# Will this change to a Trainium2 kernel pass its check?

The kernel runs 3 model parts in a row (sdxl, openelm, qwen317) on the 8 cores of one Trainium2 chip. It is written with Tile and Bass and kept as a source tree under src/, which a build step joins into one file. The check builds it, runs it in the instruction-level simulator with the race detector on, and compares the outputs with a reference. The source before the change passes.

## The change

~~~diff
--- a/src/sdxl/attn.py
+++ b/src/sdxl/attn.py
@@ -53,7 +53,6 @@
     def mix(self, i):
         s, t, m = self.s, self.s.k.t, SLOTS[i]
         heads = range(2 * i, 2 * i + m // 64)
-        warm(s, 2, 3, 1)
         for hd in heads:
             s.pe.wait(*self.put[hd])
         mp = s.k.pair[2 + i // 2][:, i % 2, 0:256]
@@ -79,10 +78,11 @@
             warm(s, 1 + u % 2, 3, 1)
             heads.normalize(u - 1)
             heads.turn(u - 2)
-            if u in (5, 9):
-                heads.mix(u // 4 - 1)
+            if u == 6:
+                heads.mix(0)
         heads.normalize(9)
         heads.turn(8)
+        heads.mix(1)
         heads.turn(9)
         heads.mix(2)
         s.finished(s.pe, *(t[n] for n in ("qT", "kTo", "kTr", "vo", "vr", "P", "PT", "ident")))
--- a/src/sdxl/ln1.py
+++ b/src/sdxl/ln1.py
@@ -25,7 +25,7 @@
     k, t, pe, act, dve = s.k, s.k.t, s.pe, s.act, s.dve
     banks = [k.pair[0][:, 0, :], k.pair[0][:, 1, :], k.pair[1][:, 0, :]]
     views = [b.bitcast(BF16).rearrange("p (k n) -> p k n", k=4) for b in banks]
-    turned = {}
+    turned, ready = {}, {}
     for j in range(2):
         pe.wait(dve, normed[j])
         for kk in range(10):
@@ -37,11 +37,11 @@
         g, b = (vec(k, name, 5 * (kk % 2) + kk // 2) for name in ("sdxl_g_a", "sdxl_b_a"))
         if kk < 4:
             act.wait(pe, turned[kk // 4])
-            act.did(act.eng.activation(out, src, Act.Identity, bias=b, scale=g))
+            ready[kk] = act, act.did(act.eng.activation(out, src, Act.Identity, bias=b, scale=g))
         else:
             dve.wait(pe, turned[kk // 4])
-            dve.did(dve.eng.tensor_scalar(out=out, in0=src, scalar1=g, scalar2=b, op0=Alu.mult, op1=Alu.add))
-    return act.n, dve.n
+            ready[kk] = dve, dve.did(dve.eng.tensor_scalar(out=out, in0=src, scalar1=g, scalar2=b, op0=Alu.mult, op1=Alu.add))
+    return {kk: ready[kk] for kk in (4, 0, 5, 6, 1, 7, 2, 8, 3, 9)}
 def run(s):
     t, st = s.k.t, s.k.t["st1"]
     s.act.eng.preload_act_table_set("natural_log_exp_and_others")
--- a/src/sdxl/qkv.py
+++ b/src/sdxl/qkv.py
@@ -5,10 +5,11 @@
 from src.sdxl import ln1
 SLOTS = (128, 128, 64)
 BANKS = dict(k=(4, 5, 6), v=(7, 0), q=(1, 2, 3))
-def products(s, q, m, n, lhs, rhs):
+def products(s, q, m, n, lhs, rhs, ready):
     ps = s.k.pair[q // 2][0:m, q % 2, 0:n]
-    for kk in range(10):
-        inst = s.pe.eng.matmul(ps, lhs(kk), rhs(kk), start=kk == 0, stop=kk == 9)
+    for i, (kk, count) in enumerate(ready.items()):
+        s.pe.wait(*count)
+        inst = s.pe.eng.matmul(ps, lhs(kk), rhs(kk), start=i == 0, stop=i == 9)
     return ps, s.pe.did(inst)
 def put(s, lane, n, out, ps, scale=1.0):
     lane.wait(s.pe, n)
@@ -21,23 +22,21 @@
         pe, act, dve, pool = s.pe, s.act, s.dve, s.pool
         s.finished(pool, t["kTo"])
         pool.did(pool.eng.memset(t["kTo"][64:128, 2, :], 0.0))
-        a, d = ln1.run(s)
-        warm(s, 4, 3, 0)
-        pe.wait(act, a)
-        pe.wait(dve, d)
+        ready = ln1.run(s)
+        warm(s, 2, 3, 0)
         hT = lambda kk: t["hT"][:, kk, :]
         for i, m in enumerate(SLOTS):
-            ps, n = products(s, BANKS["k"][i], m, 256, lambda kk: t["s_wk"][:, kk, 128 * i:128 * i + m], hT)
+            ps, n = products(s, BANKS["k"][i], m, 256, lambda kk: t["s_wk"][:, kk, 128 * i:128 * i + m], hT, ready)
             put(s, (act, dve, act)[i], n, t["kTo"][0:m, i, :], ps)
         s.ready(act, act.n, t["kTo"])
         s.ready(dve, dve.n, t["kTo"])
         for j in range(2):
-            ps, n = products(s, BANKS["v"][j], 128, 320, lambda kk: t["hT"][:, kk, 128 * j:128 * j + 128], lambda kk: t["s_wv"][:, kk, :])
+            ps, n = products(s, BANKS["v"][j], 128, 320, lambda kk: t["hT"][:, kk, 128 * j:128 * j + 128], lambda kk: t["s_wv"][:, kk, :], ready)
             put(s, (dve, act)[j], n, t["vo"][:, j, :], ps)
         s.ready(act, act.n, t["vo"])
         s.ready(dve, dve.n, t["vo"])
         for i, m in enumerate(SLOTS):
-            ps, n = products(s, BANKS["q"][i], m, 256, lambda kk: t["s_wq"][:, kk, 128 * i:128 * i + m], hT)
+            ps, n = products(s, BANKS["q"][i], m, 256, lambda kk: t["s_wq"][:, kk, 128 * i:128 * i + m], hT, ready)
             put(s, (dve, act, dve)[i], n, t["qT"][0:m, i, :], ps, 0.125)
         s.finished(pe, *(t[n] for n in ("s_wq", "s_wk", "s_wv", "hT", "xn0", "xn1", "ident", "vstage0")))
         s.finished(act, *(t[n] for n in ("qT", "hT", "junk", "st1", "vecs0", "epsc", "x1")), *k.pair)
--- a/src/sdxl/rows.py
+++ b/src/sdxl/rows.py
@@ -1,7 +1,8 @@
 from src.common.consts import turn_vectors
 from src.common.fold import halves, layer_norm, project, start_from, turn
 from src.common.order import section
-from src.sdxl import cross, cross_kv
+from src.common.warm import warm
+from src.sdxl import cross
 def keep(s, pair):
     return s.dve.did(s.dve.eng.tensor_copy(halves(s.k.t["resid"][:]), pair[:, :, 0:320]))
 def norm(s, n, i, xn, out):
@@ -13,6 +14,7 @@
     with section(k, "rows") as s:
         copy = turn_vectors(s, 1, k.pair[3][:, 1, :])
         parts = lambda i: 64 if i % 3 == 2 else 128
+        warm(s, 6, 3, 0)
         start_from(s, k.pair[0], t["xr"], t["ident"], t["rows6"][:, 0, :])
         n = project(s, k.pair[0], lambda i: t["mixR"][0:parts(i), i % 3, 64 * (i // 3):64 * (i // 3) + 64],
                     lambda i: t["s_wo"][0:parts(i), i, :], range(12), first=False)
~~~

## Review

The diff moves heads.mix calls and drops a warm call inside mix in src/sdxl/attn.py, so the PSUM banks used by turn, mix and warm matter. Starting from that hunk: which banks do scores, turn and mix write, and which waits guard them?

~~~text
$ cat -n src/sdxl/attn.py | sed -n '1,80p'
1	from src.common.arena import BF16
2	from src.common.consts import make_pairs
3	from src.common.exchange import send
4	from src.common.kernel import Act, Alu, AX
5	from src.common.order import section
6	from src.common.warm import warm
7	from src.sdxl.qkv import SLOTS
8	class Heads:
9	    def __init__(self, s):
10	        self.s = s
11	        self.exp, self.norm, self.turned, self.put = {}, {}, {}, {}
12	    def cols(self, u):
13	        st = self.s.k.t["st2"]
14	        return st[:, 3 * u:3 * u + 1], st[:, 3 * u + 1:3 * u + 2], st[:, 3 * u + 2:3 * u + 3]
15	    def scores(self, u):
16	        s, t = self.s, self.s.k.t
17	        hd, j = u // 2, u % 2
18	        i, rows = hd // 2, slice(64 * (hd % 2), 64 * (hd % 2) + 64)
19	        ps, (nmax, tot, _) = s.k.pair[0][:, u % 2, :], self.cols(u)
20	        if u > 1:
21	            s.pe.wait(*self.exp[u - 2])
22	        for half, keys in enumerate((t["kTo"], t["kTr"])):
23	            inst = s.pe.eng.matmul(ps[:, 256 * half:256 * half + 256], t["qT"][rows, i, 128 * j:128 * j + 128], keys[rows, i, :], start=True, stop=True)
24	        s.dve.wait(s.pe, s.pe.did(inst))
25	        n = s.dve.did(s.dve.eng.tensor_reduce(out=nmax, in_=ps, axis=AX.X, op=Alu.max, negate=True))
26	        s.act.wait(s.dve, n)
27	        if u >= 4:
28	            s.act.wait(s.pe, self.turned[u - 4])
29	        self.exp[u] = (s.act, s.act.did(s.act.eng.activation(t["P"][:, u % 4, :], ps, Act.Exp, bias=nmax, accum_out=tot)))
30	    def normalize(self, u):
31	        s, dve = self.s, self.s.dve
32	        _, tot, inv = self.cols(u)
33	        P = s.k.t["P"][:, u % 4, :]
34	        dve.wait(*self.exp[u])
35	        dve.wait(dve, dve.did(dve.eng.reciprocal(inv, tot)))
36	        self.norm[u] = dve.did(dve.eng.tensor_scalar(out=P, in0=P, scalar1=inv, scalar2=None, op0=Alu.mult))
37	    def turn(self, u):
38	        s, t, hd, j = self.s, self.s.k.t, u // 2, u % 2
39	        pt = s.k.pair[1][:, hd % 2, :].bitcast(BF16).rearrange("p (k n) -> p k n", k=4)
40	        s.pe.wait(s.dve, self.norm[u])
41	        if hd >= 2:
42	            s.pe.wait(*self.put[hd - 2])
43	        for kt in range(4):
44	            inst = s.pe.eng.transpose(pt[:, kt, 128 * j:128 * j + 128], t["P"][:, u % 4, 128 * kt:128 * kt + 128], t["ident"][:, :])
45	        self.turned[u] = s.pe.did(inst)
46	        if j:
47	            lane = s.dve if hd % 2 else s.act
48	            lane.wait(s.pe, self.turned[u])
49	            if hd >= 2:
50	                lane.wait(s.pe, self.mixed)
51	            out = t["PT"][:, hd % 2]
52	            self.put[hd] = (lane, lane.did(lane.eng.tensor_copy(out, pt) if hd % 2 else lane.eng.copy(out, pt)))
53	    def mix(self, i):
54	        s, t, m = self.s, self.s.k.t, SLOTS[i]
55	        heads = range(2 * i, 2 * i + m // 64)
56	        warm(s, 2, 3, 1)
57	        for hd in heads:
58	            s.pe.wait(*self.put[hd])
59	        mp = s.k.pair[2 + i // 2][:, i % 2, 0:256]
60	        for kt in range(4):
61	            v = (t["vo"], t["vr"])[kt // 2][:, kt % 2, :]
62	            for hd in heads:
63	                p = 64 * (hd % 2)
64	                inst = s.pe.eng.matmul(mp[p:p + 64, :], v[:, 64 * hd:64 * hd + 64], t["PT"][:, hd % 2, kt, :], start=kt == 0, stop=kt == 3)
65	        self.mixed = s.pe.did(inst)
66	        s.act.wait(s.pe, self.mixed)
67	        s.act.did(s.act.eng.copy(t["mixS"][0:m, :, i, :], mp[0:m, :].rearrange("p (r u) -> p r u", u=32)))
68	def run(k):
69	    t = k.t
70	    with section(k, "attn") as s:
71	        make_pairs(s)
72	        heads = Heads(s)
73	        heads.scores(0)
74	        heads.scores(1)
75	        warm(s, 8, 3, 1)
76	        heads.normalize(0)
77	        for u in range(2, 10):
78	            heads.scores(u)
79	            warm(s, 1 + u % 2, 3, 1)
80	            heads.normalize(u - 1)
~~~

Line 59 of src/sdxl/attn.py puts mix(2) in pair[3] half 0, the place the warm call added to src/sdxl/rows.py likely writes; at lines 41-42 PE waits for put before it writes a half of pair[1] again, and lines 48-50 order the copy into PT after turned and mixed. The sources import section from src/common/order.py: what do wait, did, ready, finished and section make an engine wait for?

~~~text
$ cat -n src/common/order.py | sed -n '1,75p'
1	from contextlib import contextmanager
2	class Lane:
3	    def __init__(self, name, eng, sem):
4	        self.name, self.eng, self.sem = name, eng, sem
5	        self.start()
6	    def start(self):
7	        self.n, self.seen = 0, {}
8	    def did(self, inst):
9	        inst.then_inc(self.sem, 1)
10	        self.n += 1
11	        return self.n
12	    def wait(self, lane, n=None):
13	        n = lane.n if n is None else n
14	        if self.seen.get(lane.name, 0) < n:
15	            self.eng.wait_ge(lane.sem, n)
16	            self.seen[lane.name] = n
17	class Section:
18	    def __init__(self, k, done):
19	        self.k, self.done, self.last = k, done, []
20	        self.pe, self.act, self.dve, self.pool = (k.lanes[n] for n in ("pe", "act", "dve", "pool"))
21	        for lane in k.lanes.values():
22	            lane.start()
23	    def ready(self, lane, n, *tensors):
24	        self.done.setdefault((lane.sem, n), []).extend(t[:] for t in tensors)
25	    def finished(self, lane, *tensors):
26	        self.last.append((lane, tensors))
27	    def close(self):
28	        for lane, tensors in self.last:
29	            self.ready(lane, lane.n, *tensors)
30	@contextmanager
31	def section(k, name):
32	    done = {}
33	    with k.tc.tile_critical(name=name, done=done):
34	        s = Section(k, done)
35	        yield s
36	        s.close()
~~~

Lines 12-16 of src/common/order.py show that wait asks for at least count n and is skipped if an equal or higher count was waited for; lines 23-29 tie tensors to counts. From the ready dictionary in the diff: which counts do the hT writers in src/sdxl/ln1.py take, and in which banks do their sources lie?

~~~text
$ cat -n src/sdxl/ln1.py | sed -n '1,75p'
1	from src.common.arena import BF16
2	from src.common.consts import turn_vectors, vec
3	from src.common.fold import EPS_LN
4	from src.common.kernel import Act, Alu
5	from src.common.warm import warm
6	def stats_dve(s, x, st, bn):
7	    dve = s.dve
8	    for i in range(4):
9	        n = dve.did(dve.eng.bn_stats(out=bn[:, i, :], in_=x[:, 320 * i:320 * i + 320]))
10	    dve.wait(dve, n)
11	    return dve.did(dve.eng.bn_aggr(out=st[:, 0:2], in_=bn))
12	def stats_act(s, x, st, junk):
13	    act = s.act
14	    act.wait(act, act.did(act.eng.activation(junk[:, :], x[:, :], Act.Copy, accum_out=st[:, 2:3])))
15	    act.wait(act, act.did(act.eng.activation(st[:, 0:1], st[:, 2:3], Act.Copy, scale=-1.0 / 1280)))
16	    return act.did(act.eng.activation(junk[:, :], x[:, :], Act.Square, bias=st[:, 0:1], accum_out=st[:, 1:2]))
17	def normalize(s, x, xn, st, by_act, n):
18	    act, dve = s.act, s.dve
19	    r = st[:, 3:4]
20	    act.wait(act if by_act else dve, n)
21	    act.wait(act, act.did(act.eng.activation(r, st[:, 1:2], Act.Ln, scale=1.0 / 1280 if by_act else 1.0, bias=s.k.eps[EPS_LN])))
22	    dve.wait(act, act.did(act.eng.activation(r, r, Act.Exp, scale=-0.5)))
23	    return dve.did(dve.eng.tensor_scalar(out=xn[:, :], in0=x[:, :], scalar1=st[:, 0:1], scalar2=r, op0=Alu.add if by_act else Alu.subtract, op1=Alu.mult))
24	def turn(s, normed):
25	    k, t, pe, act, dve = s.k, s.k.t, s.pe, s.act, s.dve
26	    banks = [k.pair[0][:, 0, :], k.pair[0][:, 1, :], k.pair[1][:, 0, :]]
27	    views = [b.bitcast(BF16).rearrange("p (k n) -> p k n", k=4) for b in banks]
28	    turned = {}
29	    for j in range(2):
30	        pe.wait(dve, normed[j])
31	        for kk in range(10):
32	            inst = pe.eng.transpose(views[kk // 4][:, kk % 4, 128 * j:128 * j + 128], t[f"xn{j}"][:, 256 * (kk // 2) + kk % 2:256 * (kk // 2) + 256:2], t["ident"][:, :])
33	            if kk % 4 == 3 or kk == 9:
34	                turned[kk // 4] = pe.did(inst)
35	    for kk in range(10):
36	        out, src = t["hT"][:, kk, :], views[kk // 4][:, kk % 4, :]
37	        g, b = (vec(k, name, 5 * (kk % 2) + kk // 2) for name in ("sdxl_g_a", "sdxl_b_a"))
38	        if kk < 4:
39	            act.wait(pe, turned[kk // 4])
40	            act.did(act.eng.activation(out, src, Act.Identity, bias=b, scale=g))
41	        else:
42	            dve.wait(pe, turned[kk // 4])
43	            dve.did(dve.eng.tensor_scalar(out=out, in0=src, scalar1=g, scalar2=b, op0=Alu.mult, op1=Alu.add))
44	    return act.n, dve.n
45	def run(s):
46	    t, st = s.k.t, s.k.t["st1"]
47	    s.act.eng.preload_act_table_set("natural_log_exp_and_others")
48	    copy = turn_vectors(s, 0, s.k.pair[3][:, 1, :])
49	    warm(s, 10, 3, 0)
50	    a = stats_dve(s, t["x0"], st[:, 0:4], st[:, 16:40].rearrange("p (a b) -> p a b", b=6))
51	    b = stats_act(s, t["x1"], st[:, 4:8], t["junk"])
52	    normed = [normalize(s, t["x0"], t["xn0"], st[:, 0:4], False, a)]
53	    s.dve.wait(s.dve, copy())
54	    normed.append(normalize(s, t["x1"], t["xn1"], st[:, 4:8], True, b))
55	    return turn(s, normed)
~~~

The diff drops the cross_kv import from src/sdxl/rows.py and adds a warm call: does the rest of that file use cross_kv, and what follows the warm call on pair[3]?

~~~text
$ cat -n src/sdxl/rows.py | sed -n '1,60p'
1	from src.common.consts import turn_vectors
2	from src.common.fold import halves, layer_norm, project, start_from, turn
3	from src.common.order import section
4	from src.sdxl import cross, cross_kv
5	def keep(s, pair):
6	    return s.dve.did(s.dve.eng.tensor_copy(halves(s.k.t["resid"][:]), pair[:, :, 0:320]))
7	def norm(s, n, i, xn, out):
8	    k, t = s.k, s.k.t
9	    n = layer_norm(s, k.pair[0], n, t["norm4"][:, 2 * i, :], t["norm4"][:, 2 * i + 1, :], t["xg"], xn, t["stl"], k.pair[1][:, 0, :], (3, 0))
10	    return turn(s, xn, n, out, k.pair[1][:, 1, :]), keep(s, k.pair[0])
11	def run(k):
12	    t = k.t
13	    with section(k, "rows") as s:
14	        copy = turn_vectors(s, 1, k.pair[3][:, 1, :])
15	        parts = lambda i: 64 if i % 3 == 2 else 128
16	        start_from(s, k.pair[0], t["xr"], t["ident"], t["rows6"][:, 0, :])
17	        n = project(s, k.pair[0], lambda i: t["mixR"][0:parts(i), i % 3, 64 * (i // 3):64 * (i // 3) + 64],
18	                    lambda i: t["s_wo"][0:parts(i), i, :], range(12), first=False)
19	        s.ready(s.pe, n, t["s_wo"])
20	        n, kept = norm(s, n, 0, t["c_xn"], t["h2T"])
21	        copied = copy()
22	        q = cross.queries(s, n, copied)
23	        cross.attend(s, q, kept)
24	        n = project(s, k.pair[0], lambda i: t["cmT"][:, i, :], lambda i: t["s_wco"][:, i, :], range(10), first=False)
25	        n, kept = norm(s, n, 1, t["f_xn"], t["h3S"])
26	        s.ready(s.dve, n, t["h3S"])
27	        s.finished(s.pe, *(t[x] for x in ("mixR", "xr", "rows6", "lanes2", "resid", "identf", "ident", "pair2", "h2T", "s_wco", "ckR", "cq", "cqT", "ckT",
28	                                          "cvR", "cP", "cPT", "cmT", "c_xn", "f_xn", "stl", "vstage1")), *k.pair)
29	        s.finished(s.act, *(t[x] for x in ("cq", "stl", "epsc", "stc", "cP", "cPT", "cmT")))
30	        s.finished(s.dve, *(t[x] for x in ("resid", "norm4", "xg", "vecs1", "h2T", "cq", "cqT", "ckT", "stc", "stl", "cP", "cPT", "cmT", "c_xn", "f_xn")), *k.pair)
~~~

Line 4 of src/sdxl/rows.py imports cross_kv and no later line uses it, so the dropped import is idle. Lines 27-30 list pair tiles as finished for pe and dve but not act. From warm in the diff: which calls name pair[3]?

~~~text
$ grep -rnE 'warm\(|pair\[|pair ?=|\.pair\b|cross_kv|turn_vectors' src
src/main.py:7:from src.sdxl import attn, cross_kv, ffn, loads as s_loads, plan as s_plan, qkv, rows
src/main.py:35:        cross_kv.run(k)
src/main.py:36:        cross_kv.exchange(k)
src/sdxl/cross_kv.py:8:    out, src = halves(s.k.t["norm4"][:, i, :]), pair[:, :, 0:320]
src/sdxl/cross_kv.py:12:    with section(k, "cross_kv") as s:
src/sdxl/cross_kv.py:14:        spread(s, 0, k.pair[0])
src/sdxl/cross_kv.py:15:        spread(s, 1, k.pair[1])
src/sdxl/cross_kv.py:18:            ps = k.pair[3][:, half, :].bitcast(BF16).rearrange("p (k n) -> p k n", k=8)
src/sdxl/cross_kv.py:26:        free = spread(s, 2, k.pair[2])
src/sdxl/cross_kv.py:29:        spread(s, 3, k.pair[3])
src/sdxl/cross_kv.py:31:        ps = k.pair[2][:, 0, 0:320].rearrange("p (a n) -> p a n", a=2)
src/sdxl/cross_kv.py:36:        act.did(act.eng.copy(t["ckvS"][:, :], k.pair[2][:, 0, 0:320]))
src/sdxl/cross_kv.py:38:        s.finished(act, t["memT"], t["ckvS"], t["norm4"], k.pair[1], k.pair[2], k.pair[3])
src/sdxl/cross_kv.py:39:        s.finished(dve, t["memT"], t["norm4"], k.pair[0], k.pair[2], k.pair[3])
src/sdxl/cross.py:8:    p = k.pair[2]
src/sdxl/cross.py:18:    view = lambda b: k.pair[3][:, b, :].bitcast(BF16).rearrange("p (k n) -> p k n", k=8)
src/sdxl/cross.py:23:    ps = k.pair[3][:, 0, :].bitcast(BF16)[:, 0:640].rearrange("p (j n) -> p j n", j=5)
src/sdxl/cross.py:44:    banks = [k.pair[0][:, 0, :], k.pair[0][:, 1, :], k.pair[1][:, 0, :]]
src/sdxl/cross.py:45:    turned_in = [k.pair[2][:, 0, :], k.pair[2][:, 1, :], k.pair[1][:, 1, :]]
src/sdxl/cross.py:72:        mp = k.pair[3][:, g // 2, :].rearrange("p (b n) -> p b n", b=8)
src/sdxl/cross.py:91:    warm(s, 6, 3, 1)
src/sdxl/cross.py:96:    warm(s, 2, 3, 1)
src/sdxl/cross.py:101:    start_from(s, k.pair[0], t["resid"], t["identf"], t["rows6"][:, 1, :])
src/sdxl/cross.py:104:    warm(s, 1, 3, 1)
src/sdxl/attn.py:19:        ps, (nmax, tot, _) = s.k.pair[0][:, u % 2, :], self.cols(u)
src/sdxl/attn.py:39:        pt = s.k.pair[1][:, hd % 2, :].bitcast(BF16).rearrange("p (k n) -> p k n", k=4)
src/sdxl/attn.py:56:        warm(s, 2, 3, 1)
src/sdxl/attn.py:59:        mp = s.k.pair[2 + i // 2][:, i % 2, 0:256]
src/sdxl/attn.py:75:        warm(s, 8, 3, 1)
src/sdxl/attn.py:79:            warm(s, 1 + u % 2, 3, 1)
src/sdxl/attn.py:89:        s.finished(s.act, *(t[n] for n in ("P", "PT", "mixS", "st2")), *k.pair)
src/sdxl/attn.py:90:        s.finished(s.dve, *(t[n] for n in ("P", "PT", "st2")), k.pair[0], k.pair[1])
src/sdxl/rows.py:1:from src.common.consts import turn_vectors
src/sdxl/rows.py:4:from src.sdxl import cross, cross_kv
src/sdxl/rows.py:6:    return s.dve.did(s.dve.eng.tensor_copy(halves(s.k.t["resid"][:]), pair[:, :, 0:320]))
src/sdxl/rows.py:9:    n = layer_norm(s, k.pair[0], n, t["norm4"][:, 2 * i, :], t["norm4"][:, 2 * i + 1, :], t["xg"], xn, t["stl"], k.pair[1][:, 0, :], (3, 0))
src/sdxl/rows.py:10:    return turn(s, xn, n, out, k.pair[1][:, 1, :]), keep(s, k.pair[0])
src/sdxl/rows.py:14:        copy = turn_vectors(s, 1, k.pair[3][:, 1, :])
src/sdxl/rows.py:16:        start_from(s, k.pair[0], t["xr"], t["ident"], t["rows6"][:, 0, :])
src/sdxl/rows.py:17:        n = project(s, k.pair[0], lambda i: t["mixR"][0:parts(i), i % 3, 64 * (i // 3):64 * (i // 3) + 64],
(110 lines in all)
~~~

The list showed calls of warm in attn and cross but was cut at 40 lines; src/sdxl/cross_kv.py line 29 puts spread(3) in pair[3], and lines 38-39 list pair[3] as finished on act and dve. From the import of warm in the diff: what does the body of src/common/warm.py write, and does it count on any semaphore?

~~~text
$ grep -rnE . src/common/warm.py
1:def warm(s, n, pair, b):
2:    ident = s.k.t["ident"]
3:    moving = ident[:, :].unsqueeze(1).broadcast_to([128, 4, 128])
4:    for _ in range(n):
5:        s.pe.eng.matmul(s.k.pair[pair][:, b, :], ident[:, :], moving, start=True, stop=True)
~~~

Lines 35-36 of src/main.py call cross_kv.run and cross_kv.exchange. Following that pointer from the cross_kv import the diff drops: in which order are qkv, cross_kv, attn and rows run?

~~~text
$ cat -n src/main.py | sed -n '1,60p'
1	from src.common import consts, setup
2	from src.common.kernel import Kernel
3	from src.common.order import section
4	from src.common.stream import Stream
5	from src.openelm import attn as e_attn, ffn as e_ffn, hand_over, loads as e_loads, plan as e_plan, qkv as e_qkv, tables
6	from src.qwen317 import ffn as q_ffn, intake as q_intake, loads as q_loads, plan as q_plan
7	from src.sdxl import attn, cross_kv, ffn, loads as s_loads, plan as s_plan, qkv, rows
8	STEPS = ["setup", "s_self", "s_ckv", "s_mix", "s_oproj", "s_cq", "s_rows", "s_ag", "s_ffn", "s_rs", "e_in", "e_kv", "e_attn", "e_ag", "e_ffn", "e_rs",
9	         "q_in", "q_ag", "q_ffn", "q_rs", "q_sum", "end"]
10	ALL8, FOUR = ("core_a", "core_b", "hbm"), ("core_a", "core_b")
11	def input_shard_spec():
12	    spec = {n: (None, FOUR) for n in ("sdxl_w_q", "sdxl_w_k", "sdxl_w_v")}
13	    for n in ("sdxl_w_ck", "sdxl_w_cv", "sdxl_w_gate", "sdxl_w_up", "openelm_w_gate", "openelm_w_up", "qwen317_w_gate", "qwen317_w_up"):
14	        spec[n] = (None, ALL8)
15	    for n in ("sdxl_w_down", "openelm_w_down", "qwen317_w_down"):
16	        spec[n] = (ALL8, None)
17	    return spec | {"sdxl_b_gate": (ALL8,), "sdxl_b_up": (ALL8,)}
18	def tile_stack_sdxl_openelm_qwen317_kernel(tc, ins, outs):
19	    k = Kernel(tc, ins, outs, STEPS)
20	    t = k.t
21	    for table in (consts.REGIONS, s_plan.REGIONS, e_plan.REGIONS, q_plan.REGIONS):
22	        t.place_all(table)
23	    stream = Stream(k, s_loads.loads(k) | e_loads.loads(k) | q_loads.loads(k))
24	    with tc.manual_schedule():
25	        stream.go("x", "qkv")
26	        stream.go("mem", "wo", "wcq")
27	        setup.load_first(k)
28	        with section(k, "constants") as s:
29	            consts.make(s)
30	        qkv.run(k)
31	        qkv.exchange(k)
32	        setup.load(k)
33	        attn.run(k)
34	        attn.exchange(k)
35	        cross_kv.run(k)
36	        cross_kv.exchange(k)
37	        stream.go("wco", "gate", "up", hold=["mixR", "ckR", "cvR"])
38	        rows.run(k)
39	        ffn.gather(k)
40	        setup.burst(k, "small_tables", k.pool, tables.small_loads(k))
41	        stream.go("down", "e_qkv", "e_wo", "e_up", hold=["h3Ra", "h3Rb"])
42	        ffn.run(k)
43	        ffn.exchange(k)
44	        hand_over.finish(k)
45	        stream.go("e_down", "q_down", hold=["rsR"])
46	        hand_over.run(k)
47	        e_qkv.exchange(k)
48	        stream.go("q_gate0", hold=["kvR"])
49	        e_attn.run(k)
50	        e_ffn.gather(k)
51	        hand_over.send_out(k)
52	        stream.go("q_gate1", "q_up0", hold=["e_hR"])
53	        e_ffn.run(k)
54	        e_ffn.exchange(k)
55	        stream.go("q_up1", hold=["e_rsR"])
56	        q_intake.run(k)
57	        q_ffn.gather(k)
58	        q_intake.send_out(k)
59	        stream.hold("q_hR")
60	        hand_over.store_out(k)
~~~

The earlier grep shows src/sdxl/cross_kv.py using pair[2] (line 26) and pair[3] (line 29) for spread; the warm calls in the diff name pair[3]. Which engines write and read those banks there, and for which engine's last count are they declared finished?

~~~text
$ cat -n src/sdxl/cross_kv.py | sed -n '1,60p'
1	from src.common.arena import BF16
2	from src.common.exchange import all_gather
3	from src.common.fold import add_row, halves
4	from src.common.order import section
5	def spread(s, i, pair):
6	    n, lane = add_row(s, pair, s.k.t["rows6"][:, 2 + i, :], alone=True), (s.dve, s.act)[i % 2]
7	    lane.wait(s.pe, n)
8	    out, src = halves(s.k.t["norm4"][:, i, :]), pair[:, :, 0:320]
9	    return lane, lane.did(lane.eng.tensor_copy(out, src) if lane is s.dve else lane.eng.copy(out, src))
10	def run(k):
11	    t = k.t
12	    with section(k, "cross_kv") as s:
13	        pe, act, dve = s.pe, s.act, s.dve
14	        spread(s, 0, k.pair[0])
15	        spread(s, 1, k.pair[1])
16	        put = []
17	        for half in range(2):
18	            ps = k.pair[3][:, half, :].bitcast(BF16).rearrange("p (k n) -> p k n", k=8)
19	            for i in range(8):
20	                kk = 8 * half + i
21	                inst = pe.eng.transpose(ps[:, i, :], t["mem"][:, 128 * kk:128 * kk + 128], t["ident"][:, :])
22	            n = pe.did(inst)
23	            lane, out = (act, dve)[half], t["memT"][:, 8 * half:8 * half + 8, :]
24	            lane.wait(pe, n)
25	            put.append((lane, lane.did(lane.eng.tensor_copy(out, ps) if half else lane.eng.copy(out, ps))))
26	        free = spread(s, 2, k.pair[2])
27	        pe.wait(*put[0])
28	        pe.wait(*put[1])
29	        spread(s, 3, k.pair[3])
30	        pe.wait(*free)
31	        ps = k.pair[2][:, 0, 0:320].rearrange("p (a n) -> p a n", a=2)
32	        for kk in range(16):
33	            pe.wait(*put[kk // 8])
34	            inst = pe.eng.matmul(ps, t["memT"][:, kk, :], t["s_wckv"][:, :, kk, :], start=kk == 0, stop=kk == 15)
35	        act.wait(pe, pe.did(inst))
36	        act.did(act.eng.copy(t["ckvS"][:, :], k.pair[2][:, 0, 0:320]))
37	        s.finished(pe, t["mem"], t["memT"], t["s_wckv"], t["ident"], t["rows6"], t["lanes2"])
38	        s.finished(act, t["memT"], t["ckvS"], t["norm4"], k.pair[1], k.pair[2], k.pair[3])
39	        s.finished(dve, t["memT"], t["norm4"], k.pair[0], k.pair[2], k.pair[3])
40	def exchange(k):
41	    t = k.t
42	    all_gather(k, [(t["ckR"][:], t["ckvS"][:, 0:160]), (t["cvR"][:], t["ckvS"][:, 160:320])])
~~~

warm is plain PE matmuls on ident with no increment; src/main.py runs qkv, attn, cross_kv, rows in that order, and src/sdxl/cross_kv.py lines 38-39 finish pair[3] on act and dve. From turn_vectors at line 14 of src/sdxl/rows.py: what does src/common/consts.py write?

~~~text
$ grep -rnE . src/common/consts.py
1:from src.common.arena import F32, BF16
2:from src.common.kernel import Alu
3:VECTORS = {"sdxl_g_a": (0, 5, 256, 2), "sdxl_b_a": (0, 5, 256, 2), "sdxl_b_gate": (1, 5, 128, 1), "sdxl_b_up": (1, 5, 128, 1),
4:           "openelm_g_a": (1, 4, 384, 3), "openelm_g_m": (1, 4, 384, 3), "qwen317_g_m": (1, 4, 512, 4)}
5:def places(group):
6:    out, a, b = {}, 0, 0
7:    for name, (g, rows, width, tiles) in VECTORS.items():
8:        if g == group:
9:            out[name] = (a, b)
10:            a, b = a + width, b + rows * tiles
11:    return out
12:REGIONS = [
13:    ("ident", 130048, [128, 128], BF16, "setup", "end"),
14:    ("pair2", 130560, [128, 128], F32, "setup", "end"),
15:    ("pair4", 131072, [128, 128], F32, "setup", "end"),
16:    ("vecs0", 131584, [128, 20], F32, "s_self", "s_self"),
17:    ("vecs1", 131680, [128, 50], F32, "s_rows", "end"),
18:    ("vstage0", 209152, [5, 512], BF16, "setup", "s_self"),
19:    ("vstage1", 206080, [5, 1536], BF16, "setup", "s_rows"),
20:    ("epsc", 211904, [128, 2], F32, "setup", "end"),
21:    ("lanes2", 132096, [2, 128], BF16, "setup", "e_in"),
22:    ("identf", 211968, [128, 128], F32, "setup", "end"),
23:]
24:def make(s):
25:    t, pool = s.k.t, s.pool
26:    identf = t["identf"]
27:    s.k.eps = {}
28:    n = pool.did(pool.eng.memset(identf[:, :], 1.0))
29:    for i, e in enumerate((1e-5, 1e-6)):
30:        s.k.eps[e] = t["epsc"][:, i:i + 1]
31:        pool.did(pool.eng.memset(s.k.eps[e], e))
32:    pool.wait(pool, n)
33:    pool.wait(pool, pool.did(pool.eng.affine_select(out=identf[:, :], in_=identf[:, :], pattern=[[-1, 128]], compare_op=Alu.is_equal, fill=0.0,
34:                                                    base=0, channel_multiplier=1)))
35:    pool.did(pool.eng.tensor_copy(t["ident"][:, :], identf[:, :]))
36:    pool.did(pool.eng.memset(t["mixS"][:], 0.0))
37:    lanes = t["lanes2"]
38:    n = pool.did(pool.eng.memset(lanes[:], 1.0))
39:    for sign, base in ((1, 0), (-1, 63)):
40:        pool.wait(pool, n)
(89 lines in all)
~~~

The warm call in the diff for src/sdxl/qkv.py keeps pair 3 half 0, the bank 6 that product k of slot 2 uses, and v reuses banks 7 and 0. How do put and the finished lists in that file cover hT and the pairs, on which engines?

~~~text
$ cat -n src/sdxl/qkv.py | sed -n '1,60p'
1	from src.common.exchange import to_sibling
2	from src.common.kernel import Act, Alu
3	from src.common.order import section
4	from src.common.warm import warm
5	from src.sdxl import ln1
6	SLOTS = (128, 128, 64)
7	BANKS = dict(k=(4, 5, 6), v=(7, 0), q=(1, 2, 3))
8	def products(s, q, m, n, lhs, rhs):
9	    ps = s.k.pair[q // 2][0:m, q % 2, 0:n]
10	    for kk in range(10):
11	        inst = s.pe.eng.matmul(ps, lhs(kk), rhs(kk), start=kk == 0, stop=kk == 9)
12	    return ps, s.pe.did(inst)
13	def put(s, lane, n, out, ps, scale=1.0):
14	    lane.wait(s.pe, n)
15	    if lane is s.act:
16	        return lane.did(lane.eng.activation(out, ps, Act.Copy, scale=scale))
17	    return lane.did(lane.eng.tensor_scalar(out=out, in0=ps, scalar1=scale, scalar2=None, op0=Alu.mult))
18	def run(k):
19	    t = k.t
20	    with section(k, "qkv") as s:
21	        pe, act, dve, pool = s.pe, s.act, s.dve, s.pool
22	        s.finished(pool, t["kTo"])
23	        pool.did(pool.eng.memset(t["kTo"][64:128, 2, :], 0.0))
24	        a, d = ln1.run(s)
25	        warm(s, 4, 3, 0)
26	        pe.wait(act, a)
27	        pe.wait(dve, d)
28	        hT = lambda kk: t["hT"][:, kk, :]
29	        for i, m in enumerate(SLOTS):
30	            ps, n = products(s, BANKS["k"][i], m, 256, lambda kk: t["s_wk"][:, kk, 128 * i:128 * i + m], hT)
31	            put(s, (act, dve, act)[i], n, t["kTo"][0:m, i, :], ps)
32	        s.ready(act, act.n, t["kTo"])
33	        s.ready(dve, dve.n, t["kTo"])
34	        for j in range(2):
35	            ps, n = products(s, BANKS["v"][j], 128, 320, lambda kk: t["hT"][:, kk, 128 * j:128 * j + 128], lambda kk: t["s_wv"][:, kk, :])
36	            put(s, (dve, act)[j], n, t["vo"][:, j, :], ps)
37	        s.ready(act, act.n, t["vo"])
38	        s.ready(dve, dve.n, t["vo"])
39	        for i, m in enumerate(SLOTS):
40	            ps, n = products(s, BANKS["q"][i], m, 256, lambda kk: t["s_wq"][:, kk, 128 * i:128 * i + m], hT)
41	            put(s, (dve, act, dve)[i], n, t["qT"][0:m, i, :], ps, 0.125)
42	        s.finished(pe, *(t[n] for n in ("s_wq", "s_wk", "s_wv", "hT", "xn0", "xn1", "ident", "vstage0")))
43	        s.finished(act, *(t[n] for n in ("qT", "hT", "junk", "st1", "vecs0", "epsc", "x1")), *k.pair)
44	        s.finished(dve, *(t[n] for n in ("qT", "hT", "st1", "vecs0", "x0", "x1", "xn0", "xn1")), *k.pair)
45	def exchange(k):
46	    t = k.t
47	    to_sibling(k, "siblings", [(t["kTr"], t["kTo"]), (t["vr"], t["vo"])])
~~~

Line 33 of src/common/order.py hands the done map to tile_critical; whether the warm matmuls in rows wait for the act and dve readers of pair[3] in cross_kv is open. Where do the libraries define how a critical section waits and releases?

~~~text
$ grep -rnE tile_critical lib/concourse
(library or docs, not printed)
~~~

The grep points to lib/concourse/tile_rust.pyi line 849 for tile_critical and to lines elsewhere that use it. The lines of src/sdxl/qkv.py finish every pair on act and dve. From line 33 of src/common/order.py: does entry to a section wait on the done counts of earlier sections for each tile touched, warm targets included?

~~~text
$ cat -n lib/concourse/tile_rust.pyi | sed -n '849,915p'
(library or docs, not printed)
~~~

The stub at lib/concourse/tile_rust.pyi lines 849-855 shows that tile_critical accepts the done map, not how entry waits, so the stub leaves that point open. The lines read close the hT, P, PT, put and mixed hazards. Does the changed kernel pass its check?

## Verdict

1. The change waits for hT per kk in qkv, moves mix(0) and mix(1) later, drops the warm in mix and adds one in rows.
2. hT: the old PE waited for act and dve totals. ln1.py lines 35-43 give act kk 0-3 and dve kk 4-9, in rising counts; the new order lists the ten kk once, each engine rising, so order.py line 14 skips no needed wait. Start and stop follow position. The first k product waits for all ten, before v and q reuse banks 0-2; k uses 4-6. Bank 7: ln1.py line 53 has dve wait for the copy before xn1, and PE waits for normed[1].
3. attn: put[2] at turn(5), u=7, follows mix(0) at u=6; put[3] at turn(7) follows the same mix. put[4] at turn(9) follows mix(1); its wait for turned[9] at line 48, a later PE count than mixed, guards PT. turn(8) has j=0 and writes only pair[1], after put[2]. P depends on turned, unmoved. No wait points forward: mix(1) needs put[2] and put[3], queued earlier.
4. rows: the warm writes pair[3] half 0; turn_vectors is given half 1. Its readers in cross_kv finish on act and dve (lines 38-39), and rows finishes the pairs on pe and dve. How tile_critical entry applies done was not shown: open, but likely waiting per tile. The cross_kv import is unused in rows.
5. Likely outcome: passes.

Forecast: passes.

## The check

~~~text
tile_stack_sdxl_openelm_qwen317.py: 35 modules, 1498 lines
Relative error of output 0 in the simulator: 4.828e-03
Relative error of output 1 in the simulator: 6.163e-03
Relative error of output 2 in the simulator: 7.273e-03
1 passed
~~~

## What the pass rests on

The check passed with output errors of 4.828e-03, 6.163e-03 and 7.273e-03. The hT wait in products is the leading candidate for safety. Do the docs pages say which report appears when a read is unordered with a write: RaceCondition, or the uninitialized bytes message?

~~~text
$ grep -rnE 'RaceCondition|uninitialized|race detector' docs
(library or docs, not printed)
~~~

The docs grep did not show which report comes first for an hT read. Does the check fail once the per-kk wait in products is gone?

The line s.pe.wait(*count) in products of src/sdxl/qkv.py is the order between the act and dve writes of each hT slice in ln1.turn and the PE matmuls that read it; it also orders their reads of banks 0 to 2 before v and q overwrite them. The totals a and d that PE waited for are gone. Without the line, PE goes from the two warm matmuls straight to hT, unordered with its writers, so the race detector should report a race on hT unless an unwritten slice is read first.

~~~diff
--- a/src/sdxl/qkv.py
+++ b/src/sdxl/qkv.py
@@ -8,7 +8,6 @@
 def products(s, q, m, n, lhs, rhs, ready):
     ps = s.k.pair[q // 2][0:m, q % 2, 0:n]
     for i, (kk, count) in enumerate(ready.items()):
-        s.pe.wait(*count)
         inst = s.pe.eng.matmul(ps, lhs(kk), rhs(kk), start=i == 0, stop=i == 9)
     return ps, s.pe.did(inst)
 def put(s, lane, n, out, ps, scale=1.0):
~~~

A data race: the race detector likely stops the run with a RaceCondition on hT between a PE matmul of the first k product and a dve or act write from ln1.turn.

~~~text
tile_stack_sdxl_openelm_qwen317.py: 35 modules, 1497 lines
E   concourse.bass_interp.WorkerRaceCondition: Worker process crashed during simulation: 1 (exit code 1), 2 (exit code 1), 3 (exit code 1), 4 (exit code 1), 5 (exit code 1), 6 (exit code 1), 7 (exit code 1), 8 (exit code 1)
E   Worker 1 raised bass_rust.RaceCondition: Single-core race (core 0)
E   READ(timed_kernel/hT_142) without proper synchronization with prior op WRITE(timed_kernel/hT_142) which is DVE instruction #10, but this READ is only synchronized with DVE instructions through #9.
E   Prior Instruction I-369 : DVE TensorScalarPtr wait:S[lane_pe]>=6 out=[dt.bfloat16@timed_kernel/hT_142_set+1024:[[2560, 128], [1, 256]]] in=[dt.bfloat16@pair0_set+1024:[[2048, 128], [1, 256]], dt.float32@timed_kernel/vecs0_104_set+2:[[20, 128], [1, 1]], dt.float32@timed_kernel/vecs0_104_set+12:[[20, 128], [1, 1]]] op0=AluOpType.mult reverse0=False op1=AluOpType.add reverse1=False apply_transpose=False is_tensor_scalar_addr=False is_scalar_tensor_tensor=False is_tensor_tensor_scan=False negate_second_output=False  update:S[lane_dve]++1 layer=timed_kernel
E   Current Instruction I-378 :  PE Matmult wait:S[stream2]>=16 out=[dt.float32@pair2_set:[[1024, 128], [1, 256]]] in=[dt.bfloat16@timed_kernel/hT_142_set+1024:[[2560, 128], [1, 256]], dt.bfloat16@timed_kernel/s_wk_112_set+1280:[[3200, 128], [1, 128]]] start_tensor_calc=True stop_tensor_calc=False tile_size=(128, 128) tile_position=(0, 0)  layer=timed_kernel
E   Prior WRITE AP: PhysicalAccessPattern(ap=[[2560, 128], [1, 256]], offset=1024, dtype=dt.bfloat16, dynamic_ap_info=None, memref='timed_kernel/hT_142', memsetref='timed_kernel/hT_142_set', shape_register=None, bass_ap=None)
E   Current READ AP: PhysicalAccessPattern(ap=[[2560, 128], [1, 256]], offset=1024, dtype=dt.bfloat16, dynamic_ap_info=None, memref='timed_kernel/hT_142', memsetref='timed_kernel/hT_142_set', shape_register=None, bass_ap=None)
E   Shadow view of prior WRITE:106
E   Shadow view of current READ:106
E   Prior Instruction Traceback:
E     File "test_sim_stack_sdxl_openelm_qwen317.py", line 1161, in test_tile_stack_sdxl_openelm_qwen317
E       _rtest()
E     File "test_sim_stack_sdxl_openelm_qwen317.py", line 867, in test_tile_stack_sdxl_openelm_qwen317
E       _ret = tile_stack_sdxl_openelm_qwen317_kernel(tc, ins, outs)
E     File "src/main.py:30, in tile_stack_sdxl_openelm_qwen317_kernel
E       sdxl_qkv__run(k)
E     File "src/sdxl/qkv.py:24, in sdxl_qkv__run
E       ready = sdxl_ln1__run(s)
E     File "src/sdxl/ln1.py:55, in sdxl_ln1__run
E       return sdxl_ln1__turn(s, normed)
E     File "src/sdxl/ln1.py:43, in sdxl_ln1__turn
E       ready[kk] = dve, dve.did(dve.eng.tensor_scalar(out=out, in0=src, scalar1=g, scalar2=b, op0=common_kernel__Alu.mult, op1=common_kernel__Alu.add))
E   Current Instruction Traceback:
E     File "test_sim_stack_sdxl_openelm_qwen317.py", line 1161, in test_tile_stack_sdxl_openelm_qwen317
E       _rtest()
E     File "test_sim_stack_sdxl_openelm_qwen317.py", line 867, in test_tile_stack_sdxl_openelm_qwen317
E       _ret = tile_stack_sdxl_openelm_qwen317_kernel(tc, ins, outs)
E     File "src/main.py:30, in tile_stack_sdxl_openelm_qwen317_kernel
E       sdxl_qkv__run(k)
E     File "src/sdxl/qkv.py:28, in sdxl_qkv__run
E       ps, n = sdxl_qkv__products(s, sdxl_qkv__BANKS["k"][i], m, 256, lambda kk: t["s_wk"][:, kk, 128 * i:128 * i + m], hT, ready)
E     File "src/sdxl/qkv.py:11, in sdxl_qkv__products
E       inst = s.pe.eng.matmul(ps, lhs(kk), rhs(kk), start=i == 0, stop=i == 9)
E   caused by RuntimeError: in instruction I-378: OpDebugInfo(OpDebugInfoData { op_name: None, tensorizer_id: None, filename: Some("tile_stack_sdxl_openelm_qwen317.py"), lineno: Some(1038), bass_funcname: Some("sdxl_qkv__products"), kernel_name: Some("test_tile_stack_sdxl_openelm_qwen317:timed_kernel"), 
E   (The other workers' errors are in this exception's `raised`, and on stderr.)
1 failed
~~~

## Why

In `src/sdxl/qkv.py`, `products` makes PE wait, before each `hT` slice is first read, for the act or dve count that `src/sdxl/ln1.py` recorded at that slice's write. Removing that wait stopped the run with a RaceCondition: a matmul of the first k product read `hT` at offset 1024, written by DVE instruction #10, while PE was synchronized with DVE only through #9. That isolates the wait, not the order of the ten slices. The moved `mix` calls and the new warm matmuls in `src/sdxl/rows.py` passed with the rest, but no run isolated them. In these runs, the kernel held where PE waited for counts covering each `hT` slice's write before reading it, and raced where that wait was gone.

Read before the verdict: src/sdxl/attn.py:1-80, src/common/order.py:1-75, src/sdxl/ln1.py:1-75, src/sdxl/rows.py:1-60, src/main.py:1-60, src/sdxl/cross_kv.py:1-60, src/sdxl/qkv.py:1-60, lib/concourse/tile_rust.pyi:849-915.
